# Will this change to a Trainium2 kernel pass its check?

The kernel runs 3 model parts in a row (retnet, t5enc, opt) on the 8 cores of one Trainium2 chip. It is written with Tile and Bass and kept as a source tree under src/, which a build step joins into one file. The check builds it, runs it in the instruction-level simulator with the race detector on, and compares the outputs with a reference. The source before the change passes.

## The change

~~~diff
--- a/src/common/output.py
+++ b/src/common/output.py
@@ -1,6 +1,5 @@
 from concourse import mybir
 from concourse.replica_groups import get_cc_xor_peer_info
-from src.common.costs import EVACUATE
 from src.common.dims import CORES, FS, J, P
 from src.common.env import BF
 from src.common.evac import copy
@@ -14,34 +13,33 @@
 class Results:
     def __init__(self, env):
         self.env = env
-    def send(self, index, chunk, rows):
+    def send(self, index, chunk, pieces):
         cc, slot = self.env.exchange.cc, self.env.exchange.slots[f"o{index}{chunk.index}"]
         met = self.env.exchange.met[index]
         for rank, way in arms(self.env):
             to = way(rank)
-            for i, b in enumerate(chunk.blocks):
+            for block, rows in pieces:
                 cc.remote_dma(
-                    met[b.start : b.stop, rank * FS : (rank + 1) * FS], rows(i), remote_sem=slot,
+                    met[block.start : block.stop, rank * FS : (rank + 1) * FS], rows, remote_sem=slot,
                     pid=to.peer_pid, routing_id=to.peer_routing_id, dma_engine_mask=to.peer_dma_mask,
                 )
-    def store(self, index, chunk):
+    def store(self, index, chunk, blocks):
         env, cc = self.env, self.env.exchange.cc
         rows = env.exchange.met[index][chunk.start : chunk.stop, :]
         for rank, way in arms(env):
             if rank == 0:
-                inc = len(chunk.blocks) * sum(way(r).peer_dma_mask.bit_count() for r in range(CORES))
+                inc = len(blocks) * sum(way(r).peer_dma_mask.bit_count() for r in range(CORES))
                 cc.wait_inc(env.exchange.slots[f"o{index}{chunk.index}"], inc, acquire=[rows])
                 env.nc.gpsimd.dma_start(out=env.outs[index][chunk.start : chunk.stop, :], in_=rows)
 def deliver(env, mine, chunk, index, wait):
     env.before_send(60)
-    tiles = []
-    for b in chunk.blocks:
-        tiles.append(env.tile(f"rows_out_{chunk.index}", [P, FS], BF))
-        turned = transpose_blocks(env, "small", [mine[:, j, b.here] for j in range(J)])
-        copy(env, tiles[-1][0 : b.size, :].rearrange("p (j q) -> p j q", q=P), turned)
-        yield 0
-    env.results.send(index, chunk, lambda i: tiles[i][0 : chunk.blocks[i].size, :])
+    blocks = chunk.parts
+    rows = env.tile(f"rows_out_{chunk.index}", [P, len(blocks), FS], BF)
+    for i, b in enumerate(blocks):
+        turned = transpose_blocks(env, "wide", [mine[:, j, b.here] for j in range(J)])
+        copy(env, rows[0 : b.size, i, :].rearrange("p (j q) -> p j q", q=P), turned)
+    yield 0
+    env.results.send(index, chunk, [(b, rows[0 : b.size, i, :]) for i, b in enumerate(blocks)])
     yield wait
-    env.results.store(index, chunk)
-    yield EVACUATE
+    env.results.store(index, chunk, blocks)
 
--- a/src/layout.py
+++ b/src/layout.py
@@ -40,8 +40,8 @@
     ("send_0", 768, 2),
     ("send_1", 768, 2),
     ("send_2", 384, 2),
-    ("rows_out_0", 512, 3),
-    ("rows_out_1", 512, 3),
+    ("rows_out_0", 1536, 1),
+    ("rows_out_1", 1536, 1),
     ("out_0", 1536, 1),
     ("out_1", 1536, 1),
     ("res_0", 3072, 1),
--- a/src/opt/layer.py
+++ b/src/opt/layer.py
@@ -60,5 +60,5 @@
             yield from residual.add(env, stream.place, arrivals, stream.x, after, f"opt{i}.b_down")
             if not last:
                 yield from stream.update_mean()
-        yield from output.deliver(env, after, c, 2, 5_000)
+        yield from output.deliver(env, after, c, 2, 4_000)
 
--- a/src/retnet/inputs.py
+++ b/src/retnet/inputs.py
@@ -38,7 +38,7 @@
     out = env.tile(f"res_{chunk.index}", [P, J, chunk.size], F32)
     for i, b in enumerate(chunk.blocks):
         rows = own[:, i, :]
-        turned = transpose_blocks(env, "small", [rows[:, j * P : (j + 1) * P] for j in range(J)])
+        turned = transpose_blocks(env, "wide", [rows[:, j * P : (j + 1) * P] for j in range(J)])
         copy(env, out[:, :, b.here], turned)
     return out
 
--- a/src/retnet/retention.py
+++ b/src/retnet/retention.py
@@ -40,7 +40,7 @@
     yield 3 * EVACUATE
     for i, b in enumerate(blocks):
         gated = norm.gated(i)
-        turned = transpose_blocks(env, "small", [gated[:, e * P : (e + 1) * P] for e in range(config.KV_TILES)])
+        turned = transpose_blocks(env, "wide", [gated[:, e * P : (e + 1) * P] for e in range(config.KV_TILES)])
         copy(env, out[:, :, b.here], turned)
         yield 0
     yield EVACUATE
~~~

## Review

The change rewrites src/common/output.py, moves three transposes from the tag small to the tag wide and resizes rows_out. The first question is what the unchanged output.py does with chunk.blocks.

~~~text
$ cat -n src/common/output.py | sed -n '1,60p'
1	from concourse import mybir
2	from concourse.replica_groups import get_cc_xor_peer_info
3	from src.common.costs import EVACUATE
4	from src.common.dims import CORES, FS, J, P
5	from src.common.env import BF
6	from src.common.evac import copy
7	from src.common.transpose import transpose_blocks
8	POOL = [mybir.EngineType.Pool]
9	def arms(env):
10	    for arm in env.tc.SwitchCoreId(POOL):
11	        rank = arm.logical % CORES
12	        way = lambda r, arm=arm: get_cc_xor_peer_info(arm.logical - arm.logical % CORES + r, r, node_id_4=arm.node_id_4)
13	        yield rank, way
14	class Results:
15	    def __init__(self, env):
16	        self.env = env
17	    def send(self, index, chunk, rows):
18	        cc, slot = self.env.exchange.cc, self.env.exchange.slots[f"o{index}{chunk.index}"]
19	        met = self.env.exchange.met[index]
20	        for rank, way in arms(self.env):
21	            to = way(rank)
22	            for i, b in enumerate(chunk.blocks):
23	                cc.remote_dma(
24	                    met[b.start : b.stop, rank * FS : (rank + 1) * FS], rows(i), remote_sem=slot,
25	                    pid=to.peer_pid, routing_id=to.peer_routing_id, dma_engine_mask=to.peer_dma_mask,
26	                )
27	    def store(self, index, chunk):
28	        env, cc = self.env, self.env.exchange.cc
29	        rows = env.exchange.met[index][chunk.start : chunk.stop, :]
30	        for rank, way in arms(env):
31	            if rank == 0:
32	                inc = len(chunk.blocks) * sum(way(r).peer_dma_mask.bit_count() for r in range(CORES))
33	                cc.wait_inc(env.exchange.slots[f"o{index}{chunk.index}"], inc, acquire=[rows])
34	                env.nc.gpsimd.dma_start(out=env.outs[index][chunk.start : chunk.stop, :], in_=rows)
35	def deliver(env, mine, chunk, index, wait):
36	    env.before_send(60)
37	    tiles = []
38	    for b in chunk.blocks:
39	        tiles.append(env.tile(f"rows_out_{chunk.index}", [P, FS], BF))
40	        turned = transpose_blocks(env, "small", [mine[:, j, b.here] for j in range(J)])
41	        copy(env, tiles[-1][0 : b.size, :].rearrange("p (j q) -> p j q", q=P), turned)
42	        yield 0
43	    env.results.send(index, chunk, lambda i: tiles[i][0 : chunk.blocks[i].size, :])
44	    yield wait
45	    env.results.store(index, chunk)
46	    yield EVACUATE
~~~

The old deliver loops over chunk.blocks, takes one rows_out tile per block and transposes under small; send and store both count chunk.blocks. The new code uses chunk.parts. The next question is how src/layout.py lays out rows_out, the sizes beside it and the PSUM tags.

~~~text
$ cat -n src/layout.py | sed -n '1,80p'
1	from src.common.arena import stack
2	from src.opt import plan as opt
3	from src.opt.config import EPS as OPT_EPS
4	from src.retnet import plan as retnet
5	from src.retnet.config import EPS as RET_EPS, EPS_HEAD as RET_EPS_HEAD
6	from src.t5enc import plan as t5enc
7	from src.t5enc.config import EPS as T5_EPS
8	LIMIT = 212_800
9	EPSILONS = sorted({RET_EPS, RET_EPS_HEAD, T5_EPS, OPT_EPS})
10	_COMMON = [
11	    ("zeros", 512, 1),
12	    ("ones", 256, 1),
13	    ("ones32", 512, 1),
14	    ("ident", 256, 1),
15	    ("ident32", 512, 1),
16	    ("flip", 256, 1),
17	    ("flip32", 512, 1),
18	    ("vector_rows", 256, 2),
19	    ("vectors_0", 96, 1),
20	    ("vectors_1", 256, 1),
21	    ("vectors_2", 256, 1),
22	    ("exact_0", 64, 1),
23	    ("exact_1", 128, 1),
24	    ("exact_2", 128, 1),
25	    ("eps", 32, 2),
26	    ("dev_rows_0", 768, 1),
27	    ("dev_rows_2", 768, 1),
28	    ("stat_rows_0", 1536, 1),
29	    ("stat_rows_1", 1536, 1),
30	    ("stat_rows_2", 1536, 1),
31	    ("stat_row", 1536, 2),
32	    ("square_0", 1536, 1),
33	    ("square_1", 1536, 1),
34	    ("column_0", 32, 1),
35	    ("column_1", 32, 1),
36	    ("top", 32, 16),
37	    ("diag", 512, 2),
38	    ("scale_0", 1536, 1),
39	    ("scale_1", 1536, 1),
40	    ("send_0", 768, 2),
41	    ("send_1", 768, 2),
42	    ("send_2", 384, 2),
43	    ("rows_out_0", 512, 3),
44	    ("rows_out_1", 512, 3),
45	    ("out_0", 1536, 1),
46	    ("out_1", 1536, 1),
47	    ("res_0", 3072, 1),
48	    ("res_1", 3072, 1),
49	    ("h_0", 12416, 1),
50	    ("met_0", 12288, 1),
51	]
52	_PARTS = [("part_0", 6144, 1), ("part_1", 6144, 1)]
53	SBUF, _at = stack(0, *_COMMON)
54	_parts, _end = stack(_at, *_PARTS)
55	_early, _early_end = stack(_at, *retnet.EARLY)
56	assert _early_end <= _end
57	_layers = [stack(_end, *areas) for areas in (retnet.AREAS, t5enc.AREAS, opt.AREAS)]
58	assert _layers[2][1] <= stack(_end, *t5enc.BEFORE_OPT)[1]
59	_second, LOW = stack(max(end for _, end in _layers), ("h_1", 12416, 1), ("met_1", 12288, 1))
60	for _areas in (_parts, _early, _second, *(areas for areas, _ in _layers)):
61	    SBUF |= _areas
62	LOW_LATE = _layers[2][1]
63	BANKS = {
64	    "lin": (0, 1, 2),
65	    "wide": (2, 1, 4),
66	    "ret_scores": (2, 1, 2),
67	    "ret_mix": (4, 1, 2),
68	    "t5_scores": (2, 2, 2),
69	    "t5_turn": (6, 1, 2),
70	    "opt_scores": (2, 1, 3),
71	    "opt_turn": (5, 1, 2),
72	    "small": (7, 1, 1),
73	}
74	def add_loads(stream, ins, t5_done):
75	    loads = opt.loads(ins)
76	    stream.add(retnet.loads(ins) + t5enc.loads(ins) + loads[: opt.EARLY], LOW)
77	    for load in loads[opt.EARLY :]:
78	        load.when = t5_done
79	    stream.add(loads[opt.EARLY :], LOW_LATE)
80	def vectors(ins):
~~~

BANKS in src/layout.py puts small at bank 7, and wide starts at bank 2, where ret_scores, t5_scores and opt_scores also start. The rows_out area stays at 512 times 3 against 1536 times 1. The question is which blocks chunk.blocks and chunk.parts hold, and what FS, J and P are.

~~~text
$ cat -n src/common/dims.py | sed -n '1,60p'
1	from dataclasses import dataclass
2	P = 128
3	CORES = 8
4	D = 2048
5	KT = D // P
6	FS = D // CORES
7	J = FS // P
8	BANK = 2048
9	EVERY = ("core_a", "core_b", "hbm")
10	@dataclass(frozen=True)
11	class Block:
12	    start: int
13	    size: int
14	    at: int
15	    @property
16	    def here(self):
17	        return slice(self.at, self.at + self.size)
18	    @property
19	    def stop(self):
20	        return self.start + self.size
21	@dataclass(frozen=True)
22	class Chunk:
23	    index: int
24	    start: int
25	    size: int
26	    @property
27	    def stop(self):
28	        return self.start + self.size
29	    @property
30	    def blocks(self):
31	        return [Block(self.start + at, min(P, self.size - at), at) for at in range(0, self.size, P)]
32	    @property
33	    def parts(self):
34	        cuts = [self.start, *range(self.start // P * P + P, self.stop, P), self.stop]
35	        return [Block(a, b - a, a - self.start) for a, b in zip(cuts, cuts[1:])]
36	def chunks(tokens, size):
37	    return [Chunk(i, i * size, size) for i in range(tokens // size)]
~~~

Chunk.parts cuts at multiples of 128 of the absolute position. The wide tag shares its start bank with the score tags by the BANKS table. The question is which lines of src/ take a bank under wide, small or the score and turn tags.

~~~text
$ grep -rnE '"wide"|"small"|_scores"|_turn"|"ret_mix"|\.bank\(|BANKS|psum' src
src/main.py:33:        env = Env(tc, ctx, ins, outs, layout.SBUF, layout.BANKS)
src/retnet/inputs.py:24:            turned = transpose_blocks(env, "wide", [rows[:, q * P : (q + 1) * P] for q in range(k, k + HALF)])
src/retnet/inputs.py:41:        turned = transpose_blocks(env, "small", [rows[:, j * P : (j + 1) * P] for j in range(J)])
src/retnet/tables.py:18:            turned = transpose_blocks(env, "wide", [rows[:, b.start // P, :] for b in c.blocks])
src/retnet/mlp.py:13:        pre = env.tile("ret_turn", [P, n], F32)
src/retnet/plan.py:23:    Shared([("ret_turn", 1536, 3)], [("x_junk", 4096, 1)], [("fade_gap", 3072, 1)]),
src/retnet/retention.py:16:        bank = env.bank("ret_scores")
src/retnet/retention.py:32:        bank = env.bank("ret_mix")
src/retnet/retention.py:43:        turned = transpose_blocks(env, "small", [gated[:, e * P : (e + 1) * P] for e in range(config.KV_TILES)])
src/retnet/qkvg.py:12:        banks.append(env.bank("wide"))
src/retnet/qkvg.py:18:        left, right = env.tile("ret_turn", [P, n], F32), env.tile("ret_turn", [P, n], F32)
src/common/transpose.py:5:    bank = env.bank(area, [P, 1024], BF)
src/common/stats.py:6:    c, bank = env.consts, env.bank("small")
src/common/stats.py:13:    bank, row = env.bank("small"), env.tile("stat_row", [1, 1, chunk.size], F32)
src/common/stats.py:18:    bank = env.bank("small")
src/common/stats.py:43:            bank = env.bank("small")
src/common/output.py:40:        turned = transpose_blocks(env, "small", [mine[:, j, b.here] for j in range(J)])
src/common/arena.py:17:        psum = ctx.enter_context(tc.psum_pool(name="banks", bufs=1))
src/common/arena.py:19:        self.banks = {k: Area(psum, first * BANK, width * BANK, n) for k, (first, width, n) in banks.items()}
src/common/project.py:17:            env, "wide", weight, moving, range(j, J * CORES, J), n,
src/common/project.py:31:    bank = env.bank("wide")
src/common/vectors.py:17:        turned = env.bank("small", [P, 1024], BF)
src/common/env.py:24:        return self.arena.bank(area, shape, dtype, name)
src/common/env.py:43:            bank = self.bank("lin")
src/common/linear.py:12:        bank = env.bank(area)
src/common/linear.py:20:        bank = env.bank(area)
src/common/attention.py:12:        self.weights, self.turned, self.banks = f"{name}_exp", f"{name}_turned", f"{name}_turn"
src/common/attention.py:16:    bank, last = env.bank("lin"), plan.sees(chunk.blocks[-1])
src/layout.py:63:BANKS = {
src/layout.py:65:    "wide": (2, 1, 4),
src/layout.py:66:    "ret_scores": (2, 1, 2),
src/layout.py:67:    "ret_mix": (4, 1, 2),
src/layout.py:68:    "t5_scores": (2, 2, 2),
src/layout.py:69:    "t5_turn": (6, 1, 2),
src/layout.py:70:    "opt_scores": (2, 1, 3),
src/layout.py:71:    "opt_turn": (5, 1, 2),
src/layout.py:72:    "small": (7, 1, 1),
src/opt/norm.py:49:        bank = self.env.bank("small")
src/opt/attention.py:10:    bank, known = env.bank("opt_scores"), min(made, n)
src/opt/qkv.py:28:        bank = env.bank("lin")[rows, 0 : config.QKV]
(42 lines in all)
~~~

Banks 2 to 5 belong to wide and overlap ret_scores, ret_mix and t5_scores. The bank grep shows that retention.py takes ret_scores at line 16 and ret_mix at line 32 before its transpose. The question is which of those banks is still unread when the moved transpose takes wide.

~~~text
$ cat -n src/retnet/retention.py | sed -n '1,60p'
1	from src.common.costs import EVACUATE
2	from src.common.dims import P
3	from src.common.env import ALU, BF
4	from src.common.evac import copy
5	from src.common.linear import accumulate
6	from src.common.transpose import transpose_blocks
7	from src.retnet import config
8	from src.retnet.headnorm import HeadNorm
9	def faded_scores(env, q, keys, fade, chunk):
10	    last = chunk.stop // P
11	    out = env.tile(f"ret_faded_{chunk.index}", [P, last, chunk.size], BF)
12	    for r in range(last):
13	        k, kb = keys[r * P // chunk.size], r * P % chunk.size
14	        first = max(chunk.start, r * P)
15	        at, width = first - chunk.start, chunk.stop - first
16	        bank = env.bank("ret_scores")
17	        pairs = [(k[:, i, kb : kb + P], q[:, i, at : chunk.size]) for i in range(2)]
18	        accumulate(env, bank[:, 0:width], pairs)
19	        gap = first - r * P
20	        env.nc.vector.tensor_tensor(
21	            out[:, r, at : chunk.size], bank[:, 0:width], fade[:, gap : gap + width], ALU.mult
22	        )
23	        yield 0
24	    return out
25	def run(env, q, keys, values, gate, fade, chunk):
26	    scores = yield from faded_scores(env, q, keys, fade, chunk)
27	    yield EVACUATE
28	    out = env.tile(f"ret_mixT_{chunk.index}", [P, config.KV_TILES, chunk.size], BF)
29	    blocks = chunk.blocks
30	    norm = HeadNorm(env, chunk)
31	    for i, b in enumerate(blocks):
32	        bank = env.bank("ret_mix")
33	        pairs = []
34	        for r in range(b.start // P + 1):
35	            pairs.append((scores[:, r, b.here], values[r // len(blocks)][:, r % len(blocks), :]))
36	        accumulate(env, bank[:], pairs)
37	        norm.take(i, bank[:], gate[:, i, :])
38	        yield 0
39	    norm.roots()
40	    yield 3 * EVACUATE
41	    for i, b in enumerate(blocks):
42	        gated = norm.gated(i)
43	        turned = transpose_blocks(env, "small", [gated[:, e * P : (e + 1) * P] for e in range(config.KV_TILES)])
44	        copy(env, out[:, :, b.here], turned)
45	        yield 0
46	    yield EVACUATE
47	    return out
~~~

Chunk.parts depends on the chunk size and start, which chunks(tokens, size) sets. The question is with which tokens and sizes chunks is called for the first model.

~~~text
$ grep -rnE 'chunks\(|deliver\(|\.left|TOKENS|SIZE|CHUNK|before_send|rows_out|class Line|take_turns|in_partial' src
src/retnet/config.py:2:TOKENS = 768
src/retnet/config.py:3:CHUNKS = chunks(TOKENS, 384)
src/retnet/layer.py:10:        first, second = config.CHUNKS
src/retnet/layer.py:24:        env.before_send(0)
src/retnet/layer.py:25:        first, second = config.CHUNKS
src/retnet/layer.py:26:        views = {c: env.exchange.feature_view(self.place(c)) for c in config.CHUNKS}
src/retnet/layer.py:31:        own = {c: inputs.load_own(env, c, core) for c in config.CHUNKS}
src/retnet/layer.py:40:        for c in config.CHUNKS:
src/retnet/layer.py:51:        env.before_send(56)
src/retnet/layer.py:56:        env.before_send(12)
src/retnet/layer.py:63:        env.before_send(19)
src/retnet/layer.py:69:        yield from output.deliver(env, out, c, 0, 20_000)
src/retnet/tables.py:7:BLOCKS = config.TOKENS // P
src/retnet/tables.py:15:    out = {c: [] for c in config.CHUNKS}
src/retnet/tables.py:17:        for c in config.CHUNKS:
src/retnet/tables.py:36:    gap = env.tile("fade_gap", [P, config.TOKENS], mybir.dt.int32)
src/retnet/tables.py:37:    nc.gpsimd.iota(gap[:], pattern=[[1, config.TOKENS]], base=0, channel_multiplier=-1)
src/retnet/tables.py:38:    out = env.tile("ret_fade", [P, config.TOKENS], F32)
src/retnet/tables.py:47:        out[:], out[:], pattern=[[1, config.TOKENS]], compare_op=ALU.is_ge, fill=0.0, base=0, channel_multiplier=-1
src/schedule.py:3:from src.opt.config import CHUNKS as OPT_CHUNKS
src/schedule.py:5:from src.retnet.config import CHUNKS
src/schedule.py:9:    second = t5enc.Layer(env, lambda: len(first.mixed) == len(CHUNKS))
src/schedule.py:14:            yield lambda: after in made and (layer is not third or len(second.attended) == len(CHUNKS))
src/schedule.py:16:    one = [line(first, c, (0, c), None, lambda l, _, give, c=c: l.line(c, give)) for c in CHUNKS]
src/schedule.py:17:    two = [line(second, c, (1, c), (0, c), lambda l, x, give, c=c: l.line(c, x, give)) for c in CHUNKS]
src/schedule.py:18:    start = (1, CHUNKS[0])
src/schedule.py:19:    three = [line(third, c, None, start, lambda l, x, _, c=c: l.line(c, x)) for c in OPT_CHUNKS]
src/common/output.py:35:def deliver(env, mine, chunk, index, wait):
src/common/output.py:36:    env.before_send(60)
src/common/output.py:39:        tiles.append(env.tile(f"rows_out_{chunk.index}", [P, FS], BF))
src/common/dims.py:36:def chunks(tokens, size):
src/common/project.py:10:    if env.in_partial:
src/common/project.py:11:        yield lambda: not env.in_partial
src/common/project.py:12:    env.in_partial, parts, arrivals = True, [], []
src/common/project.py:27:    env.in_partial = False
src/common/weave.py:6:class Line:
src/common/weave.py:29:        entry.left -= env.now - before
src/common/weave.py:53:        return min(ready, key=lambda e: (not e.soon, e.left))
src/common/env.py:14:        self.turn, self.in_partial, self.t5_done = 0, False, False
src/common/env.py:34:    def before_send(self, microseconds):
(74 lines in all)
~~~

Chunk sizes of the first model are 384 of 768. The question is how src/common/linear.py holds a wide bank across yields.

~~~text
$ cat -n src/common/linear.py | sed -n '1,50p'
1	from src.common.dims import J, KT
2	ARRIVAL = sorted(range(KT), key=lambda k: k % J)
3	def by_arrival(pairs):
4	    return [pairs[k] for k in ARRIVAL] if len(pairs) == KT else pairs
5	def accumulate(env, out, pairs):
6	    last = len(pairs) - 1
7	    for i, (lhsT, rhs) in enumerate(pairs):
8	        env.matmul(out, lhsT, rhs, i == 0, i == last)
9	def tiles_by_feature(env, area, weight, moving, tiles, width, evacuate):
10	    for m in tiles:
11	        yield from env.stream.wait(weight.pieces(m))
12	        bank = env.bank(area)
13	        accumulate(env, bank[:, 0:width], by_arrival(list(zip(weight.columns(m), moving, strict=True))))
14	        evacuate(m, bank[:, 0:width])
15	        weight.leave(m)
16	        yield 0
17	def tiles_by_token(env, area, tokens, weight, width, blocks, evacuate):
18	    yield from env.stream.wait(weight.names)
19	    for i, block in enumerate(blocks):
20	        bank = env.bank(area)
21	        out = bank[0 : block.size, 0:width]
22	        accumulate(env, out, by_arrival(list(zip(tokens(block), weight.rows(), strict=True))))
23	        evacuate(i, block, out)
24	        yield 0
~~~

qkvg.py line 12 appends wide banks to a list. The question is how long those banks live against a yield.

~~~text
$ cat -n src/retnet/qkvg.py | sed -n '1,50p'
1	from src.common.dims import KT, P
2	from src.common.env import ACT, ALU, BF, F32
3	from src.common.linear import accumulate, tiles_by_token
4	from src.common.weights import Rows
5	from src.retnet import config
6	def turned(env, name, area, h, cos, sin, chunk):
7	    nc, n = env.nc, chunk.size
8	    yield from env.stream.wait([name])
9	    weight = env.stream.get(name)
10	    banks = []
11	    for first in (0, 1):
12	        banks.append(env.bank("wide"))
13	        pairs = [(weight[:, k, first : config.DK : 2], h[:, k, :]) for k in range(KT)]
14	        accumulate(env, banks[-1][:, 0:n], pairs)
15	    even, odd = banks
16	    out = env.tile(f"{area}_{chunk.index}", [P, 2, n], BF)
17	    for i, (a, b, op) in enumerate(((even, odd, ALU.subtract), (odd, even, ALU.add))):
18	        left, right = env.tile("ret_turn", [P, n], F32), env.tile("ret_turn", [P, n], F32)
19	        nc.vector.tensor_tensor(left[:], a[:, 0:n], cos[:], ALU.mult)
20	        nc.vector.tensor_tensor(right[:], b[:, 0:n], sin[:], ALU.mult)
21	        nc.vector.tensor_tensor(out[:, i, :], left[:], right[:], op)
22	    env.stream.done(name)
23	    yield 0
24	    return out
25	def by_token(env, name, area, h, scale, func, chunk):
26	    weight = Rows(env.stream, name, KT, 8)
27	    out = env.tile(f"{area}_{chunk.index}", [P, len(chunk.blocks), config.DV], BF)
28	    def evacuate(i, block, bank):
29	        if func != ACT.Copy:
30	            env.other_table()
31	        env.nc.scalar.activation(out[:, i, :], bank, func, scale=scale[:, i : i + 1])
32	    tokens = lambda block: [h[:, k, block.here] for k in range(KT)]
33	    yield from tiles_by_token(env, "lin", tokens, weight, config.DV, chunk.blocks, evacuate)
34	    env.stream.done(*weight.names)
35	    return out
36	def run(env, h, scale, cos, sin, chunk):
37	    q = yield from turned(env, "ret.q.0", "ret_q", h, cos, sin, chunk)
38	    k = yield from turned(env, "ret.k.0", "ret_k", h, cos, sin, chunk)
39	    val = yield from by_token(env, "ret.v", "ret_val", h, scale, ACT.Copy, chunk)
40	    gate = yield from by_token(env, "ret.g", "ret_gate", h, scale, ACT.Silu, chunk)
41	    return q, k, val, gate
~~~

The chunk grep printed OPT_CHUNKS imported in schedule.py but not its sizes. The question is what sizes the chunks have in the opt files and where deliver, the score banks and the chunks are used there.

~~~text
$ grep -rnE 'chunks|deliver|bank|yield|collect|TOKENS|CHUNKS' src/opt
src/opt/norm.py:19:        yield Soon(ROWS)
src/opt/norm.py:32:        yield Soon(until(self.env, self.arrival))
src/opt/norm.py:46:    def take(self, m, bank, n, bias):
src/opt/norm.py:47:        self.env.nc.vector.tensor_scalar(self.columns[:, m : m + 1], bank[:, n : n + 1], bias, None, ALU.add)
src/opt/norm.py:49:        bank = self.env.bank("small")
src/opt/norm.py:51:        accumulate(self.env, bank[:, 0:1], pairs)
src/opt/norm.py:52:        self.take(m, bank, 0, bias)
src/opt/config.py:1:from src.common.dims import P, chunks
src/opt/config.py:2:TOKENS = 384
src/opt/config.py:3:CHUNKS = chunks(TOKENS, 192)
src/opt/layer.py:11:        self.keys, self.values, self.made = [], [], [0] * len(config.CHUNKS)
src/opt/layer.py:24:        scale = yield from residual.send_squares(env, stream.place, centred[:], config.EPS, c, "v")
src/opt/layer.py:25:        yield until(env, stream.send(J - 1, f"opt{i}.g_{which}", centred))
src/opt/layer.py:30:            self.keys.append(env.tile("opt_k", [P, heads.TILES, config.TOKENS], BF))
src/opt/layer.py:31:            self.values.append(heads.value_tile(env, "opt_val", config.TOKENS // P))
src/opt/layer.py:34:        q = yield from qkv.run(env, i, h, folded, scale, k, val, c)
src/opt/layer.py:36:        yield lambda: self.attended == 2 * i + c.index
src/opt/layer.py:37:        mix = yield from attention.run(env, folded, self.mask, q, k, val, c)
src/opt/layer.py:41:        return (yield from project.partial(env, f"opt{i}.o", moving, 2, stream.place, c, sums))
src/opt/layer.py:46:        yield from stream.first_mean()
src/opt/layer.py:48:            yield lambda: c.index == 0 or self.made[0] > i
src/opt/layer.py:49:            h, scale = yield from self.norm(i, "a", qkv.TILES, stream, c)
src/opt/layer.py:50:            arrivals = yield from self.attend(i, h, scale, stream, c)
src/opt/layer.py:51:            yield from residual.add(env, stream.place, arrivals, stream.x, stream.x, f"opt{i}.b_o")
src/opt/layer.py:52:            yield from stream.update_mean()
src/opt/layer.py:53:            h, scale = yield from self.norm(i, "m", config.HIDDEN_TILES, stream, c)
src/opt/layer.py:58:            arrivals = yield from mlp.run(env, i, h, self.folded[i, "m"], scale, sums, stream.place, c)
src/opt/layer.py:60:            yield from residual.add(env, stream.place, arrivals, stream.x, after, f"opt{i}.b_down")
src/opt/layer.py:62:                yield from stream.update_mean()
src/opt/layer.py:63:        yield from output.deliver(env, after, c, 2, 5_000)
src/opt/mlp.py:14:    def evacuate(m, bank):
src/opt/mlp.py:16:            folded.take(m, bank, n, env.vectors.column(f"opt{layer}.b_up", m))
src/opt/mlp.py:18:        nc.vector.tensor_tensor(pre[:], bank[:, 0:n], scale.line(), ALU.mult)
src/opt/mlp.py:21:    yield from tiles_by_feature(env, "lin", weight, moving, range(config.HIDDEN_TILES), width, evacuate)
src/opt/mlp.py:22:    yield EVACUATE
src/opt/mlp.py:24:    return (yield from partial(env, f"opt{layer}.down", moving, 2, place, chunk, sums))
src/opt/attention.py:10:    bank, known = env.bank("opt_scores"), min(made, n)
src/opt/attention.py:11:    out = bank[0 : b.size, 0:n]
src/opt/attention.py:25:    def finish(tile, bank):
src/opt/attention.py:27:        env.nc.vector.tensor_scalar(out[:, tile, :], bank, bias, None, ALU.add)
(51 lines in all)
~~~

The bank grep shows that src/common/attention.py names a turn bank at line 12 and takes lin at line 16. The question is how src/common/attention.py holds the score and turn banks across yields, since scores overlap the wide banks.

~~~text
$ cat -n src/common/attention.py | sed -n '1,80p'
1	from collections import deque
2	from src.common import heads
3	from src.common.dims import P
4	from src.common.env import BF
5	from src.common.evac import copy
6	from src.common.softmax import Weights
7	from src.common.transpose import transpose_blocks
8	from src.common.weave import until
9	PAIR = 2
10	class Plan:
11	    def __init__(self, name, scores, values, sees, ahead, latency, every):
12	        self.weights, self.turned, self.banks = f"{name}_exp", f"{name}_turned", f"{name}_turn"
13	        self.scores, self.values, self.sees = scores, values, sees
14	        self.ahead, self.latency, self.every = ahead, latency, every
15	def mix(env, plan, turned, tile, chunk):
16	    bank, last = env.bank("lin"), plan.sees(chunk.blocks[-1])
17	    for r in range(last):
18	        first = next(b for b in chunk.blocks if plan.sees(b) > r)
19	        columns = slice(first.at, chunk.size)
20	        for half in range(PAIR):
21	            head = tile * PAIR + half
22	            values = plan.values(r, head)
23	            env.matmul(
24	                bank[heads.rows(head), columns], values, turned[0 : values.shape[0], half, r, columns],
25	                r == 0, r == last - 1,
26	            )
27	    return bank[:, 0 : chunk.size]
28	def run(env, plan, chunk, finish):
29	    most = plan.sees(chunk.blocks[-1])
30	    pending, turned, ready = deque(), {}, 0.0
31	    def advance():
32	        (tile, half, b), weight, time = pending.popleft()
33	        yield until(env, time)
34	        if tile not in turned:
35	            turned[tile] = env.tile(plan.turned, [P, PAIR, most, chunk.size], BF)
36	        sees = plan.sees(b)
37	        blocks = [weight.tile[0 : b.size, r * P : (r + 1) * P] for r in range(sees)]
38	        copy(env, turned[tile][:, half, 0:sees, b.here], transpose_blocks(env, plan.banks, blocks))
39	        yield 0
40	        if half == PAIR - 1 and b == chunk.blocks[-1]:
41	            finish(tile, mix(env, plan, turned[tile], tile, chunk))
42	            yield 0
43	    for tile in range(heads.TILES):
44	        for b in chunk.blocks:
45	            for half in range(PAIR):
46	                view = plan.scores(tile * PAIR + half, b)
47	                ready = max(ready + plan.every, env.now + plan.latency)
48	                weight = Weights(env, plan.weights, view, b.size, plan.sees(b) * P)
49	                if pending:
50	                    pending[-1][1].divide()
51	                pending.append(((tile, half, b), weight, ready))
52	                yield 0
53	                if len(pending) > plan.ahead:
54	                    yield from advance()
55	    pending[-1][1].divide()
56	    while pending:
57	        yield from advance()
~~~

Chunks are 384 of 768 twice and 192 of 384 for opt, so opt chunk 1 has parts 192-256 and 256-384, in place of blocks 192-320 and 320-384. run in attention.py hands a score view to Weights. The question is whether the view is read before the next yield.

~~~text
$ cat -n src/common/softmax.py | sed -n '1,50p'
1	from concourse import mybir
2	from src.common.dims import P
3	from src.common.env import ACT, ALU, BF, F32
4	class Weights:
5	    def __init__(self, env, area, scores, rows, keys):
6	        self.env, self.rows = env, slice(0, rows)
7	        top, self.total = env.tile("top", [P, 1], F32), env.tile("top", [P, 1], F32)
8	        axes = {2: mybir.AxisListType.X, 3: mybir.AxisListType.XY}[len(scores.shape)]
9	        env.nc.vector.tensor_reduce(top[self.rows, :], scores, axis=axes, op=ALU.max, negate=True)
10	        self.tile = env.tile(area, [P, keys], BF)
11	        view = self.tile[self.rows, :]
12	        if len(scores.shape) == 3:
13	            view = view.rearrange("p (s c) -> p s c", s=scores.shape[1])
14	        env.exp_table()
15	        env.nc.scalar.activation(view, scores, ACT.Exp, bias=top[self.rows, :], accum_out=self.total[self.rows, :])
16	    def divide(self):
17	        v, view, total = self.env.nc.vector, self.tile[self.rows, :], self.total[self.rows, :]
18	        v.reciprocal(total, total)
19	        v.tensor_scalar(view, view, total, None, ALU.mult)
~~~

The retention transposes follow norm.take on a ret_mix bank on banks 4 and 5. The question is whether HeadNorm keeps reading the bank after take, in gated for example.

~~~text
$ cat -n src/retnet/headnorm.py | sed -n '1,50p'
1	from src.common.dims import P
2	from src.common.env import ACT, ALU, BF, F32
3	from src.common.roots import inverse_root
4	from src.retnet import config
5	class HeadNorm:
6	    def __init__(self, env, chunk):
7	        self.env, self.index, blocks = env, chunk.index, len(chunk.blocks)
8	        self.stats = env.tile(f"ret_cols_{chunk.index}", [P, blocks, 2], F32)
9	        self.rstd = env.tile(f"ret_cols_{chunk.index}", [P, blocks], F32)
10	        self.centred = []
11	    def take(self, i, mix, gate):
12	        v = self.env.nc.vector
13	        sums = self.env.tile("ret_bn", [P, 6], F32)
14	        v.bn_stats(sums[:], mix)
15	        v.bn_aggr(self.stats[:, i, :], sums[:])
16	        out = self.env.tile(f"ret_mix_{self.index}", [P, config.DV], F32)
17	        v.scalar_tensor_tensor(out[:], mix, self.stats[:, i, 0:1], gate, ALU.subtract, ALU.mult)
18	        self.centred.append(out)
19	    def roots(self):
20	        inverse_root(self.env, self.rstd[:], self.stats[:, :, 1], 1.0, config.EPS_HEAD)
21	    def gated(self, i):
22	        out = self.env.tile("ret_gated", [P, config.DV], BF)
23	        self.env.nc.scalar.activation(out[:], self.centred[i][:], ACT.Copy, scale=self.rstd[:, i : i + 1])
24	        return out
~~~

The lines of softmax.py and headnorm.py show that score and mix banks are read before the yields.

## Verdict

1. The change gives rows_out one tile, cuts it by chunk.parts, moves three transposes from bank 7 to wide (banks 2 to 5), and drops or shortens yields.
2. Cuts: retnet and t5enc chunks start at 0 or 384, so parts equal blocks. Opt chunk 1 starts at 192 and gets 64 plus 128 rows instead of 128 plus 64 (dims.py 31 to 35). Start, size and here come from the same Block, so destination and source agree.
3. Memory: at most 3 parts of 256 BF values are 1536 bytes, the new slot; 512 times 3 was the same area.
4. Count: store multiplies by the number of parts, 3, 3 or 2, as send does.
5. Banks: ret_scores, ret_mix, q and k, and partial banks get their readers before the next yield (retention.py 16 to 22, headnorm.py 11 to 18, qkvg.py 12 to 21, linear.py 12 to 16). Weights reads scores at once (softmax.py 9 to 15). No held bank in these lines is taken over.
6. Reuse of the single rows_out tile stays open, likely harmless.
7. Order: store still follows send on Pool, and rank 0 alone waits, for sends issued earlier on each core. The shorter wait moves it. The weightiest risk, step 5, comes out safe.

Forecast: passes.

## The check

~~~text
tile_stack_retnet_t5enc_opt.py: 48 modules, 1740 lines
Relative error of output 0 in the simulator: 4.507e-03
Relative error of output 1 in the simulator: 6.092e-03
Relative error of output 2 in the simulator: 7.601e-03
1 passed
~~~

## What the pass rests on

The check passed with the three outputs within 7.601e-03 relative error or less, which agrees with the verdict but does not show why. The question is whether the pass needs the part count that store announces to equal the number of parts that send transfers.

The inc in store covers every part from every rank, since send issues one remote_dma for each part to the met rows. It guards the read of met by the store on rank 0. With the count short by one part, the read is released while one part's worth of increments is still missing, and any mix of senders can reach the lower count. The kernel should then fail with a race on the semaphore or on the met rows, found by the race detector.

~~~diff
--- a/src/common/output.py
+++ b/src/common/output.py
@@ -28,7 +28,7 @@
         rows = env.exchange.met[index][chunk.start : chunk.stop, :]
         for rank, way in arms(env):
             if rank == 0:
-                inc = len(blocks) * sum(way(r).peer_dma_mask.bit_count() for r in range(CORES))
+                inc = (len(blocks) - 1) * sum(way(r).peer_dma_mask.bit_count() for r in range(CORES))
                 cc.wait_inc(env.exchange.slots[f"o{index}{chunk.index}"], inc, acquire=[rows])
                 env.nc.gpsimd.dma_start(out=env.outs[index][chunk.start : chunk.stop, :], in_=rows)
 def deliver(env, mine, chunk, index, wait):
~~~

The build likely goes through and the run likely stops in the race detector with a SemaphoreRace at the wait of the store, or with a RaceCondition on the met rows; a deadlock is not expected.

~~~text
tile_stack_retnet_t5enc_opt.py: 48 modules, 1740 lines
E   concourse.bass_interp.WorkerFailure: Worker process crashed during simulation: 1 (exit code 1)
E   Worker 1 raised bass_rust.NonfiniteError: met_0 has 262144 nan elements, 33.33333333333333%
E   caused by RuntimeError: in instruction I-3894: OpDebugInfo(OpDebugInfoData { op_name: None, tensorizer_id: None, filename: Some("tile_stack_retnet_t5enc_opt.py"), lineno: Some(282), bass_funcname: Some("common_output__Results.store"), kernel_name: Some("test_tile_stack_retnet_t5enc_opt:timed_kernel"), 
1 failed
~~~

## Why

In src/common/output.py, Results.send issues one remote_dma per part on each rank, and Results.store on rank 0 announces len(blocks) times the summed mask bits before its dma_start reads the met rows. With this count the check passed. With len(blocks) - 1 in its place, worker 1, which is core 0, raised NonfiniteError in Results.store: met_0 had 262144 NaN elements, a third. The runs do not isolate the move to wide, the single rows_out tile or the changed yields.

The verdict held. The forecast of the try slipped: it named SemaphoreRace or RaceCondition, but the reported failure was NaN in met_0.

Here the check passed with a store count that covered every piece sent, by blocks before the change and by parts after it, and failed with one piece per rank left out.

Read before the verdict: src/common/output.py:1-60, src/layout.py:1-80, src/common/dims.py:1-60, src/retnet/retention.py:1-60, src/common/linear.py:1-50, src/retnet/qkvg.py:1-50, src/common/attention.py:1-80, src/common/softmax.py:1-50, src/retnet/headnorm.py:1-50.
